# Will this change to a Trainium2 kernel pass its check?

The kernel runs 3 model parts in a row (gpt2xl, stablelm, starcoder3) on the 8 cores of one Trainium2 chip. It is written with Tile and Bass and kept as a source tree under src/, which a build step joins into one file. The check builds it, runs it in the instruction-level simulator with the race detector on, and compares the outputs with a reference. The source before the change passes.

## The change

~~~diff
--- a/src/common/exchange.py
+++ b/src/common/exchange.py
@@ -15,19 +15,21 @@
         sem = self.slot()
         inc = sum(self.cc.remote_dma_broadcast_einops(out, src, remote_sem=sem, sizes=sizes, **{kind: pattern}) for out, src in sends)
         self.cc.wait_inc(sem, inc, acquire=[out for out, _ in sends])
-    def to_rank0(self, out, src):
+    def to_rank0(self, out, *parts):
         cc, sem, m = self.cc, self.slot(), self.m
         peers = [get_cc_xor_peer_info(rank, rank) for rank in range(1, 8)]
         for arm in m.tc.SwitchCoreId([mybir.EngineType.Pool], n=256):
             rank = arm.logical % 8
             if rank:
                 peer = get_cc_xor_peer_info(arm.logical, rank, node_id_4=arm.node_id_4)
-                cc.remote_dma(out[rank], src, remote_sem=sem, pid=peer.peer_pid, routing_id=peer.peer_routing_id,
-                              dma_engine_mask=peer.peer_dma_mask)
+                for at, src in parts:
+                    cc.remote_dma(out[rank, at:at + src.shape[0]], src, remote_sem=sem, pid=peer.peer_pid,
+                                  routing_id=peer.peer_routing_id, dma_engine_mask=peer.peer_dma_mask)
             else:
                 cc.wait_entry_barrier(synchronizes=[out])
-                cc.wait_inc(sem, sum(p.peer_dma_mask.bit_count() for p in peers), acquire=[out[1:8]])
-        m.nc.sync.dma_start(out[0], src)
+                cc.wait_inc(sem, len(parts) * sum(p.peer_dma_mask.bit_count() for p in peers), acquire=[out[1:8]])
+        for at, src in parts:
+            m.nc.sync.dma_start(out[0, at:at + src.shape[0]], src)
 def opened(m, outs, sems):
     return m.tc.collective(replica_groups=CHIP, sems=sems, shared_outs=outs)
 
--- a/src/gpt2xl/config.py
+++ b/src/gpt2xl/config.py
@@ -6,11 +6,13 @@
 FF = 800
 FT = 7
 CHUNKS = [(n * 400, 400) for n in range(4)]
-OCHUNKS = [(0, 448), (448, 448), (896, 448), (1344, 256)]
-ROWS = 96
+ROWS = 112
+HALVES = (slice(0, 48), slice(64, 112))
 CUT = 7
 def place(b):
-    return (b - 2) % 6
+    return (b + 3) % 6
+def row(b):
+    return 16 * place(b) + 16 * (place(b) // 3)
 def krows(k):
     return min(128, D - 128 * k)
 def frows(f):
--- a/src/gpt2xl/exchanges.py
+++ b/src/gpt2xl/exchanges.py
@@ -1,20 +1,16 @@
 from src.gpt2xl import config as c
 def scatter_mix(m, x, half):
-    for blocks in ((0, 2), (2, 3)) if not half else ((0, 3),):
-        lo = 16 * c.place(3 * half + blocks[0])
-        hi = lo + 16 * (blocks[1] - blocks[0])
-        x.scatter("R (S a) i f -> S (i a) R f", (m.mixown[lo:hi, :, :], m.mix[half][:, blocks[0]:blocks[1], :]))
-def gather_h2(m, x):
-    for dst, src in zip(m.h2T, (m.h2own[:, 1, 0:c.CUT], m.h2own[:, 1, c.CUT:], m.h2own[:, 0])):
+    x.scatter("R (S a) i f -> S (i a) R f", (m.mixown[c.HALVES[1 - half]], m.mix[half]))
+def gather_h2(m, x, half):
+    own = m.h2own[half]
+    for dst, src in ((m.h2T[0], own[:, 0:c.CUT]), (m.h2T[1], own[:, c.CUT:])) if half else ((m.h2T[2], own),):
         x.gather("R p f -> S p R f", (dst.rearrange("p r k t -> p r (k t)"), src.rearrange("p k t -> p (k t)")))
 def scatter_part(m, x, b):
     x.scatter("R (S a) n -> S (R a) n", (m.recv[b], m.part[b % 2]))
-ROWS = ((64, (0, 1)), (0, (2, 3, 4, 5)))
 def send_y0(m, x, n):
-    lo, blocks = ROWS[n]
-    x.to_rank0(m.y0all[n], m.y0[lo:lo + 16 * len(blocks), :])
+    x.to_rank0(m.y0all[n], *(((0, m.y0[96:112, :]), (16, m.y0[0:48, :])) if n else ((0, m.y0[64:96, :]),)))
 def store_y0(m, n):
-    for i, b in enumerate(ROWS[n][1]):
+    for i, b in enumerate(((0, 1), (2, 3, 4, 5))[n]):
         m.nc.sync.dma_start(m.outs[0][128 * b:128 * b + 128, :].rearrange("(r a) n -> r a n", r=8), m.y0all[n][:, 16 * i:16 * i + 16, :],
                             cond=m.pid == 0, max_dma_last_dim=1600)
 
--- a/src/gpt2xl/finish.py
+++ b/src/gpt2xl/finish.py
@@ -4,7 +4,7 @@
 from src.gpt2xl import config as c
 ALU = mybir.AluOpType
 def run(m, s, blocks, banks, chunks, after=None):
-    lo, n = 16 * c.place(blocks[0]), 16 * len(blocks)
+    lo, n = c.row(blocks[0]), 16 * len(blocks)
     for i in range(0, len(chunks), 2):
         pair, use = chunks[i:i + 2], [banks[(i + g) % len(banks)] for g in range(2)]
         chains = [[(rows_of(m, 16 * j, n), m.recv[b][:, a:a + size]) for j, b in enumerate(blocks)] for a, size in pair]
--- a/src/gpt2xl/front.py
+++ b/src/gpt2xl/front.py
@@ -1,5 +1,6 @@
 from src.common import consts, warm
 from src.common.lines import section
+from src.gpt2xl import config as c
 from src.gpt2xl import head24, loads, norm1, pads, qkv, vectors
 ORDER = ("S0 S1 C0 S2 T0 C1 S3 T1 V0 C2 S4 T2 v0 V1 C3 S5 T3 v1 V2 C4 A0 v2 T4 C5 S6 A1 T5 C6 A2 T6 "
          "V3 v3 L V4 v4 B0 l V5 v5 B1 B2").split()
@@ -40,7 +41,7 @@
                     loads.out(m, s, centred[4], centred[5])
                     loads.mlp(m, s)
             elif step == "T6":
-                turned[b] = head24.turn(m, s, centred[b], m.xhat[0][0:96, :], m.bank[0:2], g_a)
+                turned[b] = head24.turn(m, s, centred[b], m.xhat[0][0:c.ROWS, :], m.bank[0:2], g_a)
             elif step[0] == "T":
                 turned[b], xhat_free[b] = norm1.turn(m, s, b, centred[b], g_a)
                 if b == 0:
--- a/src/gpt2xl/head24.py
+++ b/src/gpt2xl/head24.py
@@ -7,12 +7,13 @@
 ACT = mybir.ActivationFunctionType
 ALU = mybir.AluOpType
 AX = mybir.AxisListType
+N = c.ROWS
 def turn(m, s, mark, xhat, banks, cols):
     gains, biases = columns(m, 0, 13)
     ps = flip.transposes(m, s, xhat, [(128 * k, c.krows(k)) for k in range(c.KT)], banks, 8, mark)
     return flip.scaled(m, s, ps, lambda k: m.hTown[0:c.krows(k), k, :], gains, biases, cols, first=m.act)
 def project(m, s, bank, bias, *ready):
-    ps = bank.f32[0:96, 0:192]
+    ps = bank.f32[0:N, 0:192]
     mark = gemm.chain(m, s, ps, bank, [(m.hTown[:, k, :], m.w24[:, k, :]) for k in range(c.KT)], *ready)
     m.dve.wait(mark, bias)
     mark = m.dve.tick(m.nc.vector.tensor_tensor(m.qkv24, ps, m.b24, ALU.add))
@@ -20,25 +21,27 @@
     s.last(m.dve, m.qkv24, m.b24, bank.f32)
     return mark
 def split(m, s, bank, ready):
-    ps = bank.bf16[0:64, 0:192]
+    ps = bank.bf16[0:64, 0:2 * N]
     m.pe.wait(ready, *bank.freed)
     for i in range(2):
-        inst = m.nc.tensor.transpose(ps[:, 96 * i:96 * i + 96], m.qkv24[:, 64 * i:64 * i + 64], m.ident[0:96, 0:96])
+        inst = m.nc.tensor.transpose(ps[:, N * i:N * i + N], m.qkv24[:, 64 * i:64 * i + 64], m.ident[0:N, 0:N])
     mark = m.pe.tick(inst)
     s.last(m.pe, m.qkv24, m.ident, bank.f32)
-    flip.copied(m, s, m.act, m.kT24, ps[:, 96:192], mark, bank)
-    flip.copied(m, s, m.act, m.qT24[0:64, :], ps[:, 0:96], mark, bank)
+    flip.copied(m, s, m.act, m.kT24, ps[:, N:2 * N], mark, bank)
+    flip.copied(m, s, m.act, m.qT24[0:64, :], ps[:, 0:N], mark, bank)
 def gather(m, x):
     x.gather("R p t -> S p R t", (m.K24[0:64, :, :], m.kT24))
     x.gather("R p e -> S p R e", (m.V24[:, :, 0:64], m.qkv24[:, 128:192]))
 def load_tables(m, s):
-    own = np.array([128 * ((p + 2) % 6) + a for p in range(6) for a in range(16)], np.float32)
+    own = np.full(N, 1e6, np.float32)
+    for b in range(c.BLOCKS):
+        own[c.row(b):c.row(b) + 16] = 128 * b + np.arange(16)
     core = 16 * np.arange(8, dtype=np.float32)
     data = ((core[:, None] + own[None, :]).reshape(-1), (own[None, :] - core[:, None]).reshape(-1), own, core)
     keys, queries, rows, index = (m.nc.inline_tensor(t, name) for t, name in zip(data, ("t_keys", "t_queries", "t_rows", "t_core")))
-    marks = [m.stream.load(s, dst, [(dst, t[0:768][None, :].partition_broadcast(96))]) for dst, t in zip(m.tables, (keys, queries))]
-    marks.append(m.stream.load(s, m.bounds[0], [(m.bounds[0], rows[0:96][:, None])]))
-    marks.append(m.stream.load(s, m.bounds[1], [(m.bounds[1], index[bass.ds(m.pid, 1)][None, :].partition_broadcast(96))]))
+    marks = [m.stream.load(s, dst, [(dst, t[0:8 * N][None, :].partition_broadcast(N))]) for dst, t in zip(m.tables, (keys, queries))]
+    marks.append(m.stream.load(s, m.bounds[0], [(m.bounds[0], rows[0:N][:, None])]))
+    marks.append(m.stream.load(s, m.bounds[1], [(m.bounds[1], index[bass.ds(m.pid, 1)][None, :].partition_broadcast(N))]))
     return marks
 def masks(m, s, ready):
     g = m.nc.gpsimd
@@ -50,19 +53,19 @@
         m.pool.tick(g.tensor_scalar(m.masks24[i], m.tables[i], m.bounds[2 + i], NEVER, beyond, ALU.mult))
     s.last(m.pool, *m.bounds, *m.tables, *m.masks24)
 def attend(m, s, banks):
-    nc, one = m.nc, m.ident[0:96, 0:96]
+    nc, one, wide = m.nc, m.ident[0:N, 0:N], 4 * N
     marks = []
     for n in range(2):
-        ps = banks[n].f32[0:96, 0:384]
+        ps = banks[n].f32[0:N, 0:wide]
         m.pe.wait(*banks[n].freed)
         nc.tensor.matmul(ps, m.qT24, m.K24[:, 4 * n:4 * n + 4, :], start=True, stop=False)
-        m.dve.wait(m.pe.tick(nc.tensor.matmul(ps, one, m.masks24[0][:, 384 * n:384 * n + 384], start=False, stop=True)))
+        m.dve.wait(m.pe.tick(nc.tensor.matmul(ps, one, m.masks24[0][:, wide * n:wide * n + wide], start=False, stop=True)))
         marks.append(m.dve.tick(nc.vector.tensor_reduce(m.mx24[:, n:n + 1], ps, AX.X, ALU.max)))
         banks[n].freed = (marks[-1],)
     m.dve.wait(marks[-1])
     mark = m.dve.tick(nc.vector.tensor_reduce(m.negm24, m.mx24, AX.X, ALU.max, negate=True))
     s.last(m.dve, m.mx24, m.negm24, banks[0].f32, banks[1].f32)
-    row = banks[4].bf16[0:1, 512:608]
+    row = banks[4].bf16[0:1, 512:512 + N]
     m.pe.wait(mark, *banks[4].freed)
     m.act.wait(m.pe.tick(nc.tensor.transpose(row, m.negm24, one)))
     row = m.act.tick(nc.scalar.copy(m.qT24[64:65, :], row))
@@ -72,14 +75,14 @@
         bank = banks[2 + n]
         m.pe.wait(*bank.freed)
         for r in range(4):
-            nc.tensor.matmul(bank.f32[0:96, 96 * r:96 * r + 96], m.K24[:, 4 * n + r, :], m.qT24, start=not r, stop=False, skip_group_check=True)
-        mask = m.masks24[1][:, 384 * n:384 * n + 384]
-        m.act.wait(m.pe.tick(nc.tensor.matmul(bank.f32[0:96, 0:384], one, mask, start=False, stop=True, skip_group_check=True)))
+            nc.tensor.matmul(bank.f32[0:N, N * r:N * r + N], m.K24[:, 4 * n + r, :], m.qT24, start=not r, stop=False, skip_group_check=True)
+        mask = m.masks24[1][:, wide * n:wide * n + wide]
+        m.act.wait(m.pe.tick(nc.tensor.matmul(bank.f32[0:N, 0:wide], one, mask, start=False, stop=True, skip_group_check=True)))
         out = m.P24[:, 4 * n:4 * n + 4, :].rearrange("p r t -> p (r t)")
-        exps.append(m.act.tick(nc.scalar.activation(out, bank.f32[0:96, 0:384], ACT.Exp, scale=0.125)))
+        exps.append(m.act.tick(nc.scalar.activation(out, bank.f32[0:N, 0:wide], ACT.Exp, scale=0.125)))
         bank.freed = (exps[-1],)
     s.last(m.act, m.qT24, m.P24, *(b.f32 for b in banks[2:5]))
-    ps = banks[4].f32[0:96, 0:65]
+    ps = banks[4].f32[0:N, 0:65]
     m.pe.wait(*exps)
     for r in range(8):
         inst = nc.tensor.matmul(ps, m.P24[:, r, :], m.V24[:, r, :], start=r == 0, stop=r == 7)
--- a/src/gpt2xl/loads.py
+++ b/src/gpt2xl/loads.py
@@ -15,9 +15,10 @@
     return columns(m, s, m.wv, [(0, "w_v", 0, 192)])
 def head24(m, s):
     w = columns(m, s, m.w24, [(64 * i, name, 1536, 64) for i, name in enumerate(("w_q", "w_k", "w_v"))])
-    parts = [(m.xown[16 * c.place(b):16 * c.place(b) + 16, :], m.ins["gpt2xl_x"][bass.ds(m.pid * 16 + 128 * b, 16), :]) for b in range(c.BLOCKS)]
+    todo = [(c.row(b), b) for b in range(c.BLOCKS)] + [(48, 0)]
+    parts = [(m.xown[to:to + 16, :], m.ins["gpt2xl_x"][bass.ds(m.pid * 16 + 128 * b, 16), :]) for to, b in todo]
     x = m.stream.load(s, m.xown, parts)
-    parts = [(m.b24[:, 64 * i:64 * i + 64], m.ins["gpt2xl_" + name][1536:1600][None, :].partition_broadcast(96))
+    parts = [(m.b24[:, 64 * i:64 * i + 64], m.ins["gpt2xl_" + name][1536:1600][None, :].partition_broadcast(c.ROWS))
              for i, name in enumerate(("b_q", "b_k", "b_v"))]
     return w, x, m.stream.load(s, m.b24, parts)
 def out(m, s, *after):
@@ -28,7 +29,7 @@
     m.stream.load(s, m.wdn, tiled(m.wdn, w[0:768, :]))
     m.stream.load(s, m.wdn6, [(m.wdn6[32 * n:32 * n + 32, :], w[768:800, 400 * n:400 * n + 400]) for n in range(4)])
 def bias_out(m, s):
-    m.stream.load(s, m.rowb, [(m.rowb, m.ins["gpt2xl_b_o"][None, :].partition_broadcast(96))])
+    m.stream.load(s, m.rowb, [(m.rowb, m.ins["gpt2xl_b_o"][None, :].partition_broadcast(c.ROWS))])
 def bias_down(m, s):
-    m.stream.load(s, m.rowd, [(m.rowd, m.ins["gpt2xl_b_down"][None, :].partition_broadcast(96))])
+    m.stream.load(s, m.rowd, [(m.rowd, m.ins["gpt2xl_b_down"][None, :].partition_broadcast(c.ROWS))])
 
--- a/src/gpt2xl/norm2.py
+++ b/src/gpt2xl/norm2.py
@@ -4,21 +4,24 @@
 from src.gpt2xl.norm1 import columns
 ALU = mybir.AluOpType
 CUT = 900
-def run(m, s, stats_mark, banks):
-    st, mv = m.st[0][0:c.ROWS, :, :], m.mv[0][0:c.ROWS, :]
-    mark = norm.aggregate(m, s, st, mv, 4, stats_mark)
-    root, mark = norm.scales(m, s, mv, c.EPS, mark)
-    ready = [norm.centred(m, s, line, m.xhat2[:, a:b], m.xres[:, a:b], mv, one)
-             for line, a, b, one in ((m.dve, 0, CUT, root), (m.act, CUT, c.D, mark))]
-    m.pool.wait(mark)
-    pad = m.pool.tick(m.nc.gpsimd.memset(m.h2own[64:128, :, 12, :], 0.0))
-    s.last(m.pool, m.h2own)
+def pad(m, s):
+    m.pool.settle()
+    for t in m.h2own:
+        mark = m.pool.tick(m.nc.gpsimd.memset(t[64:128, 12, :], 0.0))
+    s.last(m.pool, *m.h2own)
+    return mark
+def centre(m, s, half, mark):
+    rows = c.HALVES[half]
+    st, mv, out, x = (t[rows] for t in (m.st[half], m.mv[half], m.xhat2, m.xres))
+    root, mark = norm.scales(m, s, mv, c.EPS, norm.aggregate(m, s, st, mv, 4, mark))
+    return [norm.centred(m, s, line, out[:, a:b], x[:, a:b], mv, one) for line, a, b, one in ((m.dve, 0, CUT, root), (m.act, CUT, c.D, mark))]
+def turn(m, s, half, banks, *ready):
     gains, biases = columns(m, 30, 43)
-    ps = flip.transposes(m, s, m.xhat2, [(128 * k, c.krows(k)) for k in range(c.KT)], banks, 9, *ready)
-    ps = [(t.rearrange("p (h t) -> p h t", h=2), mark, bank) for t, mark, bank in ps]
-    flip.scaled(m, s, ps, lambda k: m.h2own[0:c.krows(k), :, k, :], gains, biases, pad)
-def with_bias(m, s):
+    ps = flip.transposes(m, s, m.xhat2[c.HALVES[half]], [(128 * k, c.krows(k)) for k in range(c.KT)], banks, 7, *ready)
+    flip.scaled(m, s, ps, lambda k: m.h2own[half][0:c.krows(k), k, :], gains, biases)
+def with_bias(m, s, *read):
     m.pool.settle()
+    m.pool.wait(*read)
     mark = m.pool.tick(m.nc.gpsimd.tensor_tensor(m.xres, m.xres, m.rowd, ALU.add))
     s.last(m.pool, m.xres, m.rowd)
     return mark
--- a/src/gpt2xl/plan.py
+++ b/src/gpt2xl/plan.py
@@ -1,4 +1,4 @@
-from src.common.arena import F32
+from src.common.arena import BF16, F32
 from src.gpt2xl import config as c
 def place(m):
     p = m.arena.place
@@ -13,24 +13,24 @@
     m.xhat = [p(f"centred{i}", "F", 3072 + 3200 * i, [128, c.D]) for i in range(3)]
     m.PT = [p(f"PT{i}", "F", 7680 + 4608 * i, [128, 6, c.HALF]) for i in range(2)]
     m.mix = [p(f"mix{h}", "F", 16896 + 1536 * h, [128, 3, 192]) for h in range(2)]
-    m.mixown = p("mixown", "F", 0, [96, 8, 192])
-    m.mixT = p("mixT", "F", 4096, [128, c.KT, 96])
-    m.xhat2 = p("xhat2", "F", 7680, [96, c.D])
-    m.h2own = p("h2own", "F", 10880, [128, 2, c.KT, 48])
+    m.mixown = p("mixown", "F", 0, [c.ROWS, 8, 192])
+    m.mixT = [p(f"mixT{h}", "F", 4096 + 1248 * h, [128, c.KT, 48]) for h in range(2)]
+    m.xhat2 = p("xhat2", "F", 7680, [c.ROWS, c.D])
+    m.h2own = [p(f"h2own{h}", "F", 10880 + 1248 * h, [128, c.KT, 48]) for h in range(2)]
     m.part = [p(f"part{i}", "F", 4736 + 3200 * i, [128, c.D]) for i in range(2)]
     m.QT = [p(f"QT{h}", "G", 2304 * h, [128, c.SLOTS, c.HALF]) for h in range(2)]
     m.KTr = [p(f"KTr{h}", "G", 4608 + 2304 * h, [128, c.SLOTS, c.HALF]) for h in range(2)]
     m.V = p("V", "G", 9216, [128, c.BLOCKS, c.SLOTS, 65])
     m.hid = [p(f"hid{h}", "G", 5376 * h, [128, 6, c.HALF]) for h in range(2)]
     m.hid6 = [p(f"hid6{h}", "G", 5376 * h + 4608, [128, c.HALF]) for h in range(2)]
-    m.y0 = p("y0own", "G", 10752, [96, c.D])
-    m.xres = p("xres", "H", 0, [96, c.D], F32)
+    m.y0 = p("y0own", "G", 10752, [c.ROWS, c.D])
+    m.xres = p("xres", "H", 0, [c.ROWS, c.D], F32)
     m.wo = p("wo", "A", 0, [128, c.KT, c.D])
     m.wup = p("wup", "B", 0, [128, c.KT, c.FF])
     m.wdn = p("wdn", "B", 21504, [128, 6, c.D])
     m.wdn6 = p("wdn6", "B", 40704, [128, 400])
     m.wup6 = p("wup6", "F", 13408, [128, c.KT, 128])
-    m.rowd = p("rowd", "G", 10752, [96, c.D])
+    m.rowd = p("rowd", "G", 10752, [c.ROWS, c.D])
     m.stage1 = p("stage1", "H", 0, [26, 128])
     m.stage1b = p("stage1b", "H", 256, [3, 128])
     m.stage1c = p("stage1c", "H", 512, [33, 128])
@@ -42,21 +42,23 @@
     m.bv = p("bv", "K", 2528, [128, 192])
     last_head(m, p)
 def last_head(m, p):
-    m.xown = p("xown", "C", 0, [96, c.D])
-    m.rowb = p("rowb", "C", 3200, [96, c.D])
-    m.hTown = p("hTown", "C", 6400, [128, c.KT, 96])
-    m.b24 = p("b24", "C", 8896, [96, 192])
-    m.qkv24 = p("qkv24", "C", 9280, [96, 192])
-    m.kT24 = p("kT24", "C", 9664, [64, 96])
-    m.tables = [p(f"table{i}", "C", 9856 + 3072 * i, [96, 768], F32) for i in range(2)]
-    m.bounds = [p(f"bound{i}", "C", 16000 + 32 * i, [96, 1], F32) for i in range(4)]
-    m.masks24 = [p(f"mask24{i}", "C", 16128 + 1536 * i, [96, 768]) for i in range(2)]
-    m.K24 = p("K24", "C", 19200, [128, 8, 96])
-    m.V24 = p("V24", "C", 20736, [96, 8, 65])
-    m.qT24 = p("qT24", "C", 21792, [128, 96])
-    m.P24 = p("P24", "C", 21984, [96, 8, 96])
-    m.negm24 = p("negm24", "C", 23520, [96, 1])
-    m.mx24 = p("mx24", "C", 23552, [96, 2], F32)
-    m.rinv24 = p("rinv24", "C", 23584, [96, 1], F32)
-    m.mix24 = p("mix24", "C", 23616, [96, 64])
+    n, at = c.ROWS, 0
+    for name, shape, dtype in (
+            ("xown", [n, c.D], BF16), ("rowb", [n, c.D], BF16),
+            ("hTown", [128, c.KT, n], BF16), ("b24", [n, 192], BF16), ("qkv24", [n, 192], BF16), ("kT24", [64, n], BF16),
+            ("table0", [n, 8 * n], F32), ("table1", [n, 8 * n], F32), *((f"bound{i}", [n, 1], F32) for i in range(4)),
+            ("mask240", [n, 8 * n], BF16), ("mask241", [n, 8 * n], BF16),
+            ("mix24", [n, 64], BF16),
+            ("K24", [128, 8, n], BF16),
+            ("V24", [n, 8, 65], BF16), ("qT24", [128, n], BF16), ("P24", [n, 8, n], BF16),
+            ("negm24", [n, 1], BF16), ("mx24", [n, 2], F32), ("rinv24", [n, 1], F32)):
+        if name == "mix24":
+            at = max(at, 20480)
+        size = 4 if dtype == F32 else 2
+        for d in shape[1:]:
+            size *= d
+        setattr(m, name, p(name, "C", at, shape, dtype))
+        at += (size + 31) // 32 * 32
+    m.tables, m.masks24 = [m.table0, m.table1], [m.mask240, m.mask241]
+    m.bounds = [m.bound0, m.bound1, m.bound2, m.bound3]
 
--- a/src/gpt2xl/project.py
+++ b/src/gpt2xl/project.py
@@ -6,31 +6,30 @@
     m.pool.settle()
     m.pool.tick(m.nc.gpsimd.tensor_tensor(m.xres, m.xown, m.rowb, ALU.add))
     s.last(m.pool, m.xres, m.xown, m.rowb)
-def turned(m, s, banks):
-    nc, n = m.nc, c.ROWS
-    pad = m.dve.tick(nc.vector.memset(m.mixT[64:128, 12, :], 0.0))
-    s.last(m.dve, m.mixT)
-    flat = m.mixown.rearrange("p r f -> p (r f)")
+def turned(m, s, half, banks):
+    nc, rows, out, n = m.nc, c.HALVES[half], m.mixT[half], 48
+    pad = m.dve.tick(nc.vector.memset(out[64:128, 12, :], 0.0))
+    s.last(m.dve, out)
+    flat = m.mixown[rows].rearrange("p r f -> p (r f)")
     ps = flip.transposes(m, s, flat, [(128 * k, 128) for k in range(12)], banks, 8)
     last = banks[1].bf16[0:64, 4 * n:5 * n]
-    mark = m.pe.tick(nc.tensor.transpose(last, m.mix24, m.ident[0:n, 0:n]))
+    mark = m.pe.tick(nc.tensor.transpose(last, m.mix24[rows], m.ident[rows, rows]))
     s.last(m.pe, m.mix24, banks[1].f32)
-    a = flip.copied(m, s, m.dve, m.mixT[:, 0:8, :], banks[0].bf16[:, 0:8 * n].rearrange("p (k t) -> p k t", t=n), ps[0][1], banks[0])
-    b = flip.copied(m, s, m.act, m.mixT[:, 8:12, :], banks[1].bf16[:, 0:4 * n].rearrange("p (k t) -> p k t", t=n), mark, banks[1])
-    b = flip.copied(m, s, m.act, m.mixT[0:64, 12, :], last, mark, banks[1])
+    a = flip.copied(m, s, m.dve, out[:, 0:8, :], banks[0].bf16[:, 0:8 * n].rearrange("p (k t) -> p k t", t=n), ps[0][1], banks[0])
+    b = flip.copied(m, s, m.act, out[:, 8:12, :], banks[1].bf16[:, 0:4 * n].rearrange("p (k t) -> p k t", t=n), mark, banks[1])
+    b = flip.copied(m, s, m.act, out[0:64, 12, :], last, mark, banks[1])
     return a, b, pad
-def multiply(m, s, ready, banks):
-    nc = m.nc
-    for n, (a, size) in enumerate(c.OCHUNKS):
-        bank = banks[n]
-        ps = bank.f32[0:c.ROWS, 0:size]
-        pairs = [(m.mixT[:, k, :], m.wo[:, k, a:a + size]) for k in range(c.KT)]
-        m.dve.wait(gemm.chain(m, s, ps, bank, pairs, *ready))
-        mark = m.dve.tick(nc.vector.tensor_tensor(m.xres[:, a:a + size], ps, m.xres[:, a:a + size], ALU.add))
-        bank.freed = (mark,)
-        s.last(m.dve, bank.f32)
+def multiply(m, s, half, n, banks, *ready):
+    rows, pair = c.HALVES[half], c.CHUNKS[2 * n:2 * n + 2]
+    chains = [[(m.mixT[half][:, k, :], m.wo[:, k, a:a + size]) for k in range(c.KT)] for a, size in pair]
+    outs, read = gemm.beside(m, s, 48, 400, banks, chains, *ready)
+    m.dve.wait(read)
+    for g, (a, size) in enumerate(pair):
+        x = m.xres[rows, a:a + size]
+        mark = m.dve.tick(m.nc.vector.tensor_tensor(x, outs[g], x, ALU.add))
+        banks[g].freed = (mark,)
         m.dve.wait(mark)
-        mark = m.dve.tick(nc.vector.bn_stats(m.st[0][0:c.ROWS, n, :], m.xres[:, a:a + size]))
-    s.last(m.dve, m.xres, m.st[0])
+        mark = m.dve.tick(m.nc.vector.bn_stats(m.st[half][rows, 2 * n + g, :], x))
+    s.last(m.dve, m.xres, m.st[half], *(b.f32 for b in banks))
     return mark
 
--- a/src/schedule.py
+++ b/src/schedule.py
@@ -24,7 +24,7 @@
     front.start(m)
     vectors.first(m)
     consts.make(m)
-    scratch = m.mixT.rearrange("p k t -> p (k t)")
+    scratch = m.mixT[0].rearrange("p k t -> p (k t)")
     consts.pick(m, scratch[:, 0:128].rearrange("p (r a) -> p r a", r=8))
     constants3.pick8(m, scratch[:, 128:192].rearrange("p (r a) -> p r a", r=8))
     constants3.make(m)
@@ -44,21 +44,32 @@
     with section(m, "head24") as s:
         head24.attend(m, s, m.bank[0:5])
 def gpt2xl_middle(m, x):
-    with section(m, "project") as s:
-        mixT = project.turned(m, s, m.bank[0:2])
+    with section(m, "project1") as s:
+        pad = norm2.pad(m, s)
+        one = project.turned(m, s, 1, m.bank[0:2])
         keys3.load(m, s, m.Kn, "k_past", m.pe.mark())
-        hidden2.gate_weights(m, s)
         pads.repeated(m, s)
-        mark = project.multiply(m, s, mixT, m.bank[2:6])
-        norm2.run(m, s, mark, m.bank[6:8] + m.bank[0:2])
-    exchanges.gather_h2(m, x)
-    with section(m, "keys") as s:
-        norm2.with_bias(m, s)
-        keys3.turn(m, s, m.bank[2:6])
+        project.multiply(m, s, 1, 0, m.bank[2:4], *one)
+        zero = project.turned(m, s, 0, m.bank[6:8])
+        mark = project.multiply(m, s, 1, 1, m.bank[4:6])
+        ready = norm2.centre(m, s, 1, mark)
+        project.multiply(m, s, 0, 0, m.bank[0:2], *zero)
+        mark = project.multiply(m, s, 0, 1, m.bank[2:4])
+        norm2.turn(m, s, 1, m.bank[6:8], *ready, pad)
+    exchanges.gather_h2(m, x, 1)
+    with section(m, "project0") as s:
+        ready = norm2.centre(m, s, 0, mark)
+        keys3.turn(m, s, m.bank[0:4], range(7))
+        norm2.turn(m, s, 0, m.bank[6:8], *ready)
+        keys3.turn(m, s, m.bank[0:4], range(7, 9))
+        norm2.with_bias(m, s, *ready)
+    exchanges.gather_h2(m, x, 0)
 def gpt2xl_up(m):
     def loads_of_the_next(mark):
-        weights(m, s, [(m.wd2, "stablelm_w_down")], mark)
+        m.sp.wait(mark)
+        hidden2.gate_weights(m, s)
         hidden2.up_weights(m, s)
+        weights(m, s, [(m.wd2, "stablelm_w_down")])
         down2.load_selectors(m, s)
     with section(m, "up1") as s:
         up.run(m, s, 1, m.bank[0:4], ((0, 1, 2, 3), (4, 5, 6)), loads_of_the_next)
@@ -85,7 +96,7 @@
     exchanges.send_y0(m, x, 0)
 def ahead(m, x):
     low, high = m.bank[0:4], m.bank[4:8]
-    block(m, x, 5, high)
+    block(m, x, 2, high)
     with section(m, "ahead") as s:
         ready = ahead2.hidden(m, s, m.bank[0:3], lambda mark: project3.load(m, s, mark))
         first = ahead2.down(m, s, 0, (m.bank[3], m.bank[4]), ready)
@@ -95,9 +106,9 @@
     with section(m, "ahead_b") as s:
         second(s)
     enter3.gather_parts(m, x, 1)
-    block(m, x, 2, low, lambda s: (enter3.selectors(m, s), down2.select(m, s, m.hid2, slice(64, 192))))
-    block(m, x, 3, high)
-    block(m, x, 4, low)
+    block(m, x, 3, low, lambda s: (enter3.selectors(m, s), down2.select(m, s, m.hid2, slice(64, 192))))
+    block(m, x, 4, high)
+    block(m, x, 5, low)
     m.todo.add(hidden2.units(m, m.bank[5:8]) + down2.units(m, (m.bank[7], m.bank[5], m.bank[6])))
 def starcoder3_enter(m, x):
     with section(m, "rows3") as s:
@@ -115,7 +126,8 @@
     project3.scatter(m, x)
     down2.scatter_a(m, x)
     with section(m, "finish_b") as s:
-        finish.run(m, s, (2, 3, 4, 5), m.bank[0:4], c1.CHUNKS)
+        finish.run(m, s, (3, 4, 5), m.bank[0:4], c1.CHUNKS)
+        finish.run(m, s, (2,), m.bank[0:4], c1.CHUNKS)
         m.todo.fill(s)
     exchanges.send_y0(m, x, 1)
     with section(m, "backlog") as s:
@@ -169,7 +181,7 @@
         consts.turned(m, s, m.stage1c, m.cols1, 30, 33, m.bank[6])
         consts.turned(m, s, m.stage2, m.cols2, 0, 32, m.bank[7])
         constants3.gains(m, s, m.bank[5])
-    phase(m, 5, [m.mixown, m.K24, m.V24], gpt2xl_attention)
+    phase(m, 4, [m.mixown, m.K24, m.V24], gpt2xl_attention)
     phase(m, 3, m.h2T, gpt2xl_middle)
     gpt2xl_up(m)
     phase(m, 5, [*m.recv[0:2], m.h1A, m.h1B, m.y0all[0]], gpt2xl_down)
--- a/src/stablelm/down.py
+++ b/src/stablelm/down.py
@@ -49,7 +49,7 @@
              for g in range(4)]
     bank.freed = tuple(marks)
 def send(m, x):
-    x.to_rank0(m.y1all, m.y1)
+    x.to_rank0(m.y1all, (0, m.y1))
 def store(m):
     for to, n, src in ((0, 8, m.y1all[:, 0:8, :]), (64, 16, m.y1all[4:8, 8:24, :]), (128, 16, m.y1all[0:4, 8:24, :])):
         m.nc.sync.dma_start(m.outs[1][to:to + 64, :].rearrange("(r a) n -> r a n", a=n), src, cond=m.pid == 0, max_dma_last_dim=2048)
--- a/src/starcoder3/keys.py
+++ b/src/starcoder3/keys.py
@@ -4,9 +4,10 @@
     src = m.ins["starcoder3_" + name].rearrange("t g (p j) e -> p g t (j e)", j=c.NJ)
     parts = [(dst[:, 3 * g:3 * g + 3, :, :].rearrange("p t j e -> p t (j e)"), src[:, g, :, :]) for g in range(2)]
     return m.stream.load(s, dst, parts, *after)
-def turn(m, s, banks):
+def turn(m, s, banks, portions=range(9), *ready):
     flat, out = (t.rearrange("p a j e -> p (a j) e") for t in (m.Kn, m.KT3))
-    for n in range(9):
+    m.pe.wait(*ready)
+    for n in portions:
         bank, w = banks[n % len(banks)], min(8, 66 - 8 * n)
         m.pe.wait(*bank.freed)
         for i in range(w):
~~~

## Review

The change repacks the gpt2xl rows from 96 to 112, splits the projection and second norm into halves, and moves block order. First question: which tiles does src/gpt2xl/plan.py place in regions C, F, G, H, and at what offsets?

~~~text
$ cat -n src/gpt2xl/plan.py | sed -n '1,70p'
1	from src.common.arena import F32
2	from src.gpt2xl import config as c
3	def place(m):
4	    p = m.arena.place
5	    m.hT = [p(f"hT{h}", "D", h * 9984, [128, c.KT, c.HALF]) for h in range(2)]
6	    tiles = ((9984, c.CUT), (15360, c.KT - c.CUT), (0, c.KT))
7	    m.h2T = [p(f"h2T{i}", "D", at, [128, 8, n, 48]) for i, (at, n) in enumerate(tiles)]
8	    m.recv = [p(f"recv{b}", "D", at, [128, c.D]) for b, at in enumerate((9984, 13184, 0, 3200, 6400, 9600))]
9	    m.wqk = p("wqk", "E", 0, [128, c.KT, 384])
10	    m.wv = p("wv", "E", 9984, [128, c.KT, 192])
11	    m.w24 = p("w24", "E", 14976, [128, c.KT, 192])
12	    m.xt = [p(f"xt{b}", "A", 3200 * b, [128, c.D]) for b in range(c.BLOCKS)]
13	    m.xhat = [p(f"centred{i}", "F", 3072 + 3200 * i, [128, c.D]) for i in range(3)]
14	    m.PT = [p(f"PT{i}", "F", 7680 + 4608 * i, [128, 6, c.HALF]) for i in range(2)]
15	    m.mix = [p(f"mix{h}", "F", 16896 + 1536 * h, [128, 3, 192]) for h in range(2)]
16	    m.mixown = p("mixown", "F", 0, [96, 8, 192])
17	    m.mixT = p("mixT", "F", 4096, [128, c.KT, 96])
18	    m.xhat2 = p("xhat2", "F", 7680, [96, c.D])
19	    m.h2own = p("h2own", "F", 10880, [128, 2, c.KT, 48])
20	    m.part = [p(f"part{i}", "F", 4736 + 3200 * i, [128, c.D]) for i in range(2)]
21	    m.QT = [p(f"QT{h}", "G", 2304 * h, [128, c.SLOTS, c.HALF]) for h in range(2)]
22	    m.KTr = [p(f"KTr{h}", "G", 4608 + 2304 * h, [128, c.SLOTS, c.HALF]) for h in range(2)]
23	    m.V = p("V", "G", 9216, [128, c.BLOCKS, c.SLOTS, 65])
24	    m.hid = [p(f"hid{h}", "G", 5376 * h, [128, 6, c.HALF]) for h in range(2)]
25	    m.hid6 = [p(f"hid6{h}", "G", 5376 * h + 4608, [128, c.HALF]) for h in range(2)]
26	    m.y0 = p("y0own", "G", 10752, [96, c.D])
27	    m.xres = p("xres", "H", 0, [96, c.D], F32)
28	    m.wo = p("wo", "A", 0, [128, c.KT, c.D])
29	    m.wup = p("wup", "B", 0, [128, c.KT, c.FF])
30	    m.wdn = p("wdn", "B", 21504, [128, 6, c.D])
31	    m.wdn6 = p("wdn6", "B", 40704, [128, 400])
32	    m.wup6 = p("wup6", "F", 13408, [128, c.KT, 128])
33	    m.rowd = p("rowd", "G", 10752, [96, c.D])
34	    m.stage1 = p("stage1", "H", 0, [26, 128])
35	    m.stage1b = p("stage1b", "H", 256, [3, 128])
36	    m.stage1c = p("stage1c", "H", 512, [33, 128])
37	    m.st = [p(f"st{i}", "K", at, [128, 4, 6], F32) for i, at in enumerate((2304, 2112))]
38	    m.mv = [p(f"mv{i}", "K", at, [128, 4], F32) for i, at in enumerate((2400, 2208))]
39	    m.mx = [p(f"mx{i}", "K", at, [128, 3, 2], F32) for i, at in enumerate((1760, 1824))]
40	    m.negm = p("negm", "K", 2432, [128, c.SLOTS, c.BLOCKS])
41	    m.rinv = [p(f"rinv{i}", "K", at, [128, 3], F32) for i, at in enumerate((2496, 2240))]
42	    m.bv = p("bv", "K", 2528, [128, 192])
43	    last_head(m, p)
44	def last_head(m, p):
45	    m.xown = p("xown", "C", 0, [96, c.D])
46	    m.rowb = p("rowb", "C", 3200, [96, c.D])
47	    m.hTown = p("hTown", "C", 6400, [128, c.KT, 96])
48	    m.b24 = p("b24", "C", 8896, [96, 192])
49	    m.qkv24 = p("qkv24", "C", 9280, [96, 192])
50	    m.kT24 = p("kT24", "C", 9664, [64, 96])
51	    m.tables = [p(f"table{i}", "C", 9856 + 3072 * i, [96, 768], F32) for i in range(2)]
52	    m.bounds = [p(f"bound{i}", "C", 16000 + 32 * i, [96, 1], F32) for i in range(4)]
53	    m.masks24 = [p(f"mask24{i}", "C", 16128 + 1536 * i, [96, 768]) for i in range(2)]
54	    m.K24 = p("K24", "C", 19200, [128, 8, 96])
55	    m.V24 = p("V24", "C", 20736, [96, 8, 65])
56	    m.qT24 = p("qT24", "C", 21792, [128, 96])
57	    m.P24 = p("P24", "C", 21984, [96, 8, 96])
58	    m.negm24 = p("negm24", "C", 23520, [96, 1])
59	    m.mx24 = p("mx24", "C", 23552, [96, 2], F32)
60	    m.rinv24 = p("rinv24", "C", 23584, [96, 1], F32)
61	    m.mix24 = p("mix24", "C", 23616, [96, 64])
~~~

The printed lines give the old tiles: region C held last_head up to mix24 at 23616, F held mixown, mixT, xhat2, h2own. Hazard one: the larger C packing may meet a foreign tile. Which sections does src/schedule.py hold, and where do the middle phase and its loads stand before the change?

~~~text
$ cat -n src/schedule.py | sed -n '1,80p'
1	from concourse import mybir
2	from src.common import consts, exchange, warm
3	from src.common.lines import section
4	from src.common.stream import tiled
5	from src.gpt2xl import attention, down, exchanges, finish, front, head24, loads, norm2, pads, project, up, vectors
6	from src.gpt2xl import config as c1
7	from src.stablelm import ahead as ahead2
8	from src.stablelm import config as c2
9	from src.stablelm import down as down2
10	from src.stablelm import enter as enter2
11	from src.stablelm import hidden as hidden2
12	from src.starcoder3 import constants as constants3
13	from src.starcoder3 import enter as enter3
14	from src.starcoder3 import keys as keys3
15	from src.starcoder3 import output as output3
16	from src.starcoder3 import project as project3
17	from src.starcoder3 import rotary as rotary3
18	from src.starcoder3 import scores as scores3
19	from src.starcoder3 import values as values3
20	def weights(m, s, names, *after):
21	    for dst, name in names:
22	        m.stream.load(s, dst, tiled(dst, m.ins[name]), *after)
23	def prologue(m):
24	    front.start(m)
25	    vectors.first(m)
26	    consts.make(m)
27	    scratch = m.mixT.rearrange("p k t -> p (k t)")
28	    consts.pick(m, scratch[:, 0:128].rearrange("p (r a) -> p r a", r=8))
29	    constants3.pick8(m, scratch[:, 128:192].rearrange("p (r a) -> p r a", r=8))
30	    constants3.make(m)
31	    pads.first(m)
32	def gpt2xl_attention(m, x):
33	    head24.gather(m, x)
34	    state = ({}, {}, {})
35	    attention.run_a(m, state)
36	    exchanges.scatter_mix(m, x, 0)
37	    attention.run_b(m, state)
38	    exchanges.scatter_mix(m, x, 1)
39	    with section(m, "own") as s:
40	        project.residual(m, s)
41	        constants3.signed_sine(m, s)
42	    with section(m, "b_down") as s:
43	        loads.bias_down(m, s)
44	    with section(m, "head24") as s:
45	        head24.attend(m, s, m.bank[0:5])
46	def gpt2xl_middle(m, x):
47	    with section(m, "project") as s:
48	        mixT = project.turned(m, s, m.bank[0:2])
49	        keys3.load(m, s, m.Kn, "k_past", m.pe.mark())
50	        hidden2.gate_weights(m, s)
51	        pads.repeated(m, s)
52	        mark = project.multiply(m, s, mixT, m.bank[2:6])
53	        norm2.run(m, s, mark, m.bank[6:8] + m.bank[0:2])
54	    exchanges.gather_h2(m, x)
55	    with section(m, "keys") as s:
56	        norm2.with_bias(m, s)
57	        keys3.turn(m, s, m.bank[2:6])
58	def gpt2xl_up(m):
59	    def loads_of_the_next(mark):
60	        weights(m, s, [(m.wd2, "stablelm_w_down")], mark)
61	        hidden2.up_weights(m, s)
62	        down2.load_selectors(m, s)
63	    with section(m, "up1") as s:
64	        up.run(m, s, 1, m.bank[0:4], ((0, 1, 2, 3), (4, 5, 6)), loads_of_the_next)
65	def block(m, x, b, banks, before=None):
66	    with section(m, f"down{b}") as s:
67	        if before:
68	            before(s)
69	        down.run(m, s, b, banks)
70	    exchanges.scatter_part(m, x, b)
71	def gpt2xl_down(m, x):
72	    low, high = m.bank[0:4], m.bank[4:8]
73	    block(m, x, 0, high)
74	    block(m, x, 1, low)
75	    with section(m, "up0") as s:
76	        up.run(m, s, 0, high, [(f,) for f in range(3)])
77	        mark = finish.run(m, s, (0, 1), low, c2.STATS, enter2.statistics(m, s))
78	        centred = enter2.centre(m, s, mark)
79	        down2.residual(m, s, centred[0])
80	        down2.select(m, s, m.hidA, slice(0, 64))
~~~

How are zones sized in src/common/arena.py, and is an overlap detected or allowed?

~~~text
$ cat -n src/common/arena.py | sed -n '1,50p'
1	from concourse import mybir
2	BF16, F32 = mybir.dt.bfloat16, mybir.dt.float32
3	P = 128
4	SLAB = 212_800
5	ZONE = dict(
6	    A=0,
7	    B=41_600,
8	    C=84_800,
9	    D=129_856,
10	    E=149_824,
11	    F=166_720,
12	    G=186_688,
13	    H=202_112,
14	    K=208_512,
15	)
16	class Bank:
17	    def __init__(self, nc, n):
18	        self.f32 = nc.alloc_psum_tensor(f"bank{n}", [P, 512], F32)[:]
19	        self.bf16 = self.f32.bitcast(BF16)
20	        self.freed = ()
21	class Arena:
22	    def __init__(self, nc):
23	        self.nc = nc
24	        self.base = (nc.sbuf_base + 31) // 32 * 32
25	        self.slab = nc.alloc_sbuf_tensor("slab", [P, SLAB], mybir.dt.uint8)
26	        self.bank = [Bank(nc, n) for n in range(8)]
27	        self.whole = {b.f32.tensor.name: b.f32 for b in self.bank}
28	    def place(self, name, zone, at, shape, dtype=BF16):
29	        size = 4 if dtype == F32 else 2
30	        for n in shape[1:]:
31	            size *= n
32	        start = ZONE[zone] + at
33	        assert start % 32 == 0 and start + size <= SLAB, (name, start, size)
34	        t = self.nc.alloc_sbuf_tensor_at(name, list(shape), dtype, offset=self.base + start)[:]
35	        self.whole[t.tensor.name] = t
36	        return t
~~~

How do Line and Section in src/common/lines.py order one engine after another, and what does Section.last promise across sections?

~~~text
$ cat -n src/common/lines.py | sed -n '1,70p'
1	from contextlib import contextmanager
2	class Line:
3	    def __init__(self, m, name, engine, step=1):
4	        self.name, self.e, self.sem, self.step = name, engine, m.tc.alloc_semaphore("line_" + name), step
5	        self.n, self.seen, self.part = 0, {}, None
6	    def tick(self, inst):
7	        inst.then_inc(self.sem, self.step)
8	        self.n += self.step
9	        return self, self.n, self.part
10	    def wait(self, *marks):
11	        for mark in marks:
12	            if mark is None or mark[2] != self.part or self.seen.get(mark[0].name, 0) >= mark[1]:
13	                continue
14	            self.seen[mark[0].name] = mark[1]
15	            self.e.wait_ge(mark[0].sem, mark[1])
16	    def mark(self):
17	        return self, self.n, self.part
18	    def settle(self):
19	        self.wait(self.mark())
20	class Section:
21	    def __init__(self, m, serial):
22	        self.m, self.ends, self.serial = m, {}, serial
23	    def last(self, line, *tensors):
24	        for t in tensors:
25	            name = t.tensor.name
26	            self.ends.setdefault(name, [self.m.arena.whole[name], {}])[1][line.name] = (line, line.n)
27	    def fill(self, done):
28	        for t, by in self.ends.values():
29	            for line, n in by.values():
30	                done.setdefault((line.sem, n), []).append(t)
31	        for line in self.m.lines:
32	            if line.n:
33	                done.setdefault((line.sem, line.n), [])
34	@contextmanager
35	def section(m, name):
36	    done, s = {}, Section(m, m.sections)
37	    m.sections += 1
38	    for line in m.lines:
39	        line.n, line.seen, line.part = 0, {}, s.serial
40	    with m.tc.tile_critical(name=name, done=done):
41	        yield s
42	        s.fill(done)
43	def make(m):
44	    nc = m.nc
45	    m.sections = 0
46	    m.pe, m.act, m.dve, m.pool, m.sp = (
47	        Line(m, n, e) for n, e in (("pe", nc.tensor), ("act", nc.scalar), ("dve", nc.vector), ("pool", nc.gpsimd), ("sp", nc.sync)))
48	    m.lines = [m.pe, m.act, m.dve, m.pool, m.sp]
~~~

The new project.multiply uses gemm.beside with rows 48 and two banks. How does beside in src/common/gemm.py place its chains, and what do outs and read mean?

~~~text
$ cat -n src/common/gemm.py | sed -n '1,60p'
1	from concourse import mybir
2	def chain(m, s, out, bank, pairs, *ready, later=None):
3	    m.pe.wait(*ready, *bank.freed)
4	    n = len(pairs)
5	    for k, (lhsT, rhs, *at) in enumerate(pairs):
6	        m.pe.wait(*(later or {}).get(k, ()))
7	        to = out[:, at[0]:at[0] + rhs.shape[-1]] if at else out
8	        inst = m.nc.tensor.matmul(to, lhsT, rhs, start=k == 0, stop=k == n - 1)
9	    mark = m.pe.tick(inst)
10	    _listed(m, s, [bank], pairs)
11	    return mark
12	def _listed(m, s, banks, pairs):
13	    seen = set()
14	    for t in (*(bank.f32 for bank in banks), *(t for pair in pairs for t in pair[:2])):
15	        if t.tensor.name not in seen:
16	            seen.add(t.tensor.name)
17	            s.last(m.pe, t)
18	def twins(m, s, rows, cols, bank, pairs, *ready, later=None):
19	    parts = [bank.f32[a:a + rows, 0:cols] for a in (0, 64)]
20	    m.pe.wait(*ready, *bank.freed)
21	    n = len(pairs)
22	    for k, (lhsT, rhs) in enumerate(pairs):
23	        m.pe.wait((later or {}).get(k))
24	        inst = m.nc.tensor.matmul(parts[k % 2], lhsT, rhs, start=k < 2, stop=k >= n - 2, tile_position=(0, 64 * (k % 2)))
25	    mark = m.pe.tick(inst)
26	    _listed(m, s, [bank], pairs)
27	    return parts, mark
28	def beside(m, s, rows, cols, banks, chains, *ready, later=None):
29	    outs = [bank.f32[a:a + rows, 0:cols] for bank, a in zip(banks, (0, 64))]
30	    m.pe.wait(*ready, *banks[0].freed, *banks[1].freed)
31	    for k in range(max(map(len, chains))):
32	        m.pe.wait((later or {}).get(k))
33	        for g in range(2):
34	            for lhsT, rhs, *at in chains[g][k:k + 1]:
35	                a = at[0] if at else 0
36	                inst = m.nc.tensor.matmul(outs[g][:, a:a + rhs.shape[-1]], lhsT, rhs, start=k == 0, stop=k == len(chains[g]) - 1,
37	                                          tile_position=(lhsT.start_partition(), 64 * g))
38	    mark = m.pe.tick(inst)
39	    _listed(m, s, banks, [*chains[0], *chains[1]])
40	    return outs, mark
41	def summed(m, s, out, low, high, tmp, mark, bank):
42	    m.act.wait(mark)
43	    a = m.act.tick(m.nc.scalar.copy(tmp, low))
44	    m.dve.wait(a)
45	    d = m.dve.tick(m.nc.vector.tensor_tensor(out, tmp, high, mybir.AluOpType.add))
46	    bank.freed = (a, d)
47	    s.last(m.act, tmp, bank.f32)
48	    s.last(m.dve, out, tmp, bank.f32)
~~~

The files show one gap-free slab of zones, marks that hold only inside one section, and beside using partitions 0 and 64 of two banks. Open hazard: block 2 now lands recv2 at D 0 before the ahead section. Which stablelm tiles lie in D?

~~~text
$ cat -n src/stablelm/plan.py | sed -n '1,45p'
1	from src.common.arena import F32
2	from src.stablelm import config as c
3	def place(m):
4	    p = m.arena.place
5	    m.wg = p("wg", "C", 0, [128, c.KT, 640])
6	    m.wu = p("wu", "C", 20480, [128, c.KT, 640])
7	    m.wgu = p("wgu", "C", 40960, [128, c.KT, 128])
8	    m.wd2 = p("wd2", "A", 0, [128, c.FT, c.D])
9	    m.sel = p("sel", "G", 14976, [96, c.NA + c.NB])
10	    m.xhatl = p("xhatl", "E", 8192, [96, c.D])
11	    m.gained = p("gained", "E", 12288, [128, 256], F32)
12	    m.h1own = p("h1own", "G", 13952, [128, 2, c.KT, 16])
13	    m.h1sel = p("h1sel", "F", 4096, [128, c.KT, 16])
14	    m.h1A = p("h1A", "E", 0, [128, 8, 256])
15	    m.h1B = p("h1B", "E", 4096, [128, 8, 256])
16	    m.siluA = p("siluA", "G", 5376, [128, c.FT, c.NA], F32)
17	    m.hidA = p("hidA", "F", 11136, [128, c.FT, c.NA])
18	    m.partA = [p(f"partA{n}", "F", 2048 * n, [64, c.D // 2]) for n in range(2)]
19	    m.recvA = p("recvA", "F", 12672, [64, c.D])
20	    m.hid2 = p("hid2", "G", 5376, [128, c.FT, c.NB])
21	    m.silu = [p(f"silu{i}", "G", 6912 + 512 * i, [128, c.NB], F32) for i in range(2)]
22	    m.part2 = [p(f"part2{n}", "G", 2048 * n, [128, 1024]) for n in range(2)]
23	    m.recvB = p("recvB", "E", 8192, [128, c.D])
24	    m.y1 = p("y1own", "C", 0, [24, c.D])
25	    m.st2 = p("st2", "K", 1824, [96, 5, 6], F32)
26	    m.mv2 = p("mv2", "K", 2272, [96, 4], F32)
~~~

What does src/stablelm/ahead.py read in hidden and down, between the first block of the ahead phase and the later three?

~~~text
$ cat -n src/stablelm/ahead.py | sed -n '1,60p'
1	from concourse import mybir
2	from src.common import flip, gemm
3	from src.stablelm import config as c
4	ACT = mybir.ActivationFunctionType
5	ALU = mybir.AluOpType
6	def tiles(m, s, weights, bank, first=0, after_first=None):
7	    for f, w in enumerate(weights, first):
8	        for k in range(c.KT):
9	            inst = m.nc.tensor.matmul(bank.f32[:, c.NA * f:c.NA * f + c.NA], w[:, k, :], m.h1A[:, 0:4, 16 * k:16 * k + 16],
10	                                      start=k == 0, stop=k == c.KT - 1)
11	        if after_first and f == first:
12	            after_first(m.pe.tick(inst))
13	    return m.pe.tick(inst)
14	def hidden(m, s, banks, after_first):
15	    act, dve, cols = m.nc.scalar, m.nc.vector, [slice(128 * f, 128 * f + 128) for f in range(5)]
16	    gates, *ups = (bank.f32[:, 0:384].rearrange("p (f t) -> p f t", t=c.NA) for bank in banks)
17	    m.pe.wait(*banks[0].freed, *banks[1].freed, *banks[2].freed)
18	    ready = tiles(m, s, [m.wg[:, :, a] for a in cols] + [m.wgu], banks[0], after_first=after_first)
19	    m.act.wait(ready)
20	    act.activation(m.siluA[:, 0:5, :], gates[:, 0:5, :], ACT.Silu)
21	    a = m.act.tick(act.activation(m.siluA[0:64, 5, :], gates[0:64, 5, :], ACT.Silu))
22	    m.dve.wait(a, ready)
23	    dve.tensor_tensor(m.hidA[0:64, 5, :], m.siluA[0:64, 5, :], gates[64:128, 5, :], ALU.mult)
24	    marks = []
25	    for lo, hi, bank, up in ((0, 3, banks[1], ups[0]), (3, 5, banks[2], ups[1])):
26	        m.dve.wait(tiles(m, s, [m.wu[:, :, a] for a in cols[lo:hi]], bank, lo))
27	        marks.append(m.dve.tick(dve.tensor_tensor(m.hidA[:, lo:hi, :], m.siluA[:, lo:hi, :], up[:, lo:hi, :], ALU.mult)))
28	        bank.freed = (marks[-1],)
29	    banks[0].freed = (a, marks[0])
30	    s.last(m.pe, m.h1A, m.wg, m.wu, m.wgu, *(b.f32 for b in banks))
31	    s.last(m.act, m.siluA, banks[0].f32)
32	    s.last(m.dve, m.siluA, m.hidA, *(b.f32 for b in banks))
33	    return marks
34	def down(m, s, n, banks, ready):
35	    chains = [[(m.hidA[0:c.drows(f), f, :], m.wd2[0:c.drows(f), f, a:a + 512]) for f in range(c.FT)] for a in (1024 * n, 1024 * n + 512)]
36	    outs, mark = gemm.beside(m, s, c.NA, 512, banks, chains, ready[0], later={3: ready[1]})
37	    def follow(s):
38	        for g, line in enumerate((m.dve, m.act)):
39	            flip.copied(m, s, line, m.partA[n][:, 512 * g:512 * g + 512], outs[g], mark, banks[g])
40	    return follow
~~~

Which outputs and semaphore counts does src/schedule.py give each phase, and in which phase may remote writes into recv2 to recv5 begin?

~~~text
$ cat -n src/schedule.py | sed -n '158,200p'
158	    output3.store(m)
159	def phase(m, sems, outs, *stages):
160	    with exchange.opened(m, outs, sems) as cc:
161	        x = exchange.Phase(m, cc)
162	        for stage in stages:
163	            stage(m, x)
164	        assert x.used == sems, x.used
165	def run(m):
166	    prologue(m)
167	    front.run(m)
168	    with section(m, "vectors") as s:
169	        consts.turned(m, s, m.stage1c, m.cols1, 30, 33, m.bank[6])
170	        consts.turned(m, s, m.stage2, m.cols2, 0, 32, m.bank[7])
171	        constants3.gains(m, s, m.bank[5])
172	    phase(m, 5, [m.mixown, m.K24, m.V24], gpt2xl_attention)
173	    phase(m, 3, m.h2T, gpt2xl_middle)
174	    gpt2xl_up(m)
175	    phase(m, 5, [*m.recv[0:2], m.h1A, m.h1B, m.y0all[0]], gpt2xl_down)
176	    phase(m, 15, [*m.recv[2:6], m.p16, m.p8, m.q72, m.kn, m.vn, m.mixall, m.recvA, m.recvB, m.y0all[1], m.y1all, m.y2],
177	          ahead, lambda m, x: starcoder3_attend(m, x, *starcoder3_enter(m, x)), starcoder3_leave)
~~~

How does src/common/exchange.py order remote writes with local readers, and how does the wait in to_rank0 count increments before the change?

~~~text
$ cat -n src/common/exchange.py | sed -n '1,50p'
1	from concourse import mybir
2	from concourse.replica_groups import get_cc_xor_peer_info
3	CHIP = [list(range(8))]
4	class Phase:
5	    def __init__(self, m, cc):
6	        self.m, self.cc, self.used = m, cc, 0
7	    def slot(self):
8	        self.used += 1
9	        return self.cc.sems[self.used - 1]
10	    def gather(self, pattern, *sends, **sizes):
11	        self._send("repeat", pattern, sends, sizes)
12	    def scatter(self, pattern, *sends, **sizes):
13	        self._send("rearrange", pattern, sends, sizes)
14	    def _send(self, kind, pattern, sends, sizes):
15	        sem = self.slot()
16	        inc = sum(self.cc.remote_dma_broadcast_einops(out, src, remote_sem=sem, sizes=sizes, **{kind: pattern}) for out, src in sends)
17	        self.cc.wait_inc(sem, inc, acquire=[out for out, _ in sends])
18	    def to_rank0(self, out, src):
19	        cc, sem, m = self.cc, self.slot(), self.m
20	        peers = [get_cc_xor_peer_info(rank, rank) for rank in range(1, 8)]
21	        for arm in m.tc.SwitchCoreId([mybir.EngineType.Pool], n=256):
22	            rank = arm.logical % 8
23	            if rank:
24	                peer = get_cc_xor_peer_info(arm.logical, rank, node_id_4=arm.node_id_4)
25	                cc.remote_dma(out[rank], src, remote_sem=sem, pid=peer.peer_pid, routing_id=peer.peer_routing_id,
26	                              dma_engine_mask=peer.peer_dma_mask)
27	            else:
28	                cc.wait_entry_barrier(synchronizes=[out])
29	                cc.wait_inc(sem, sum(p.peer_dma_mask.bit_count() for p in peers), acquire=[out[1:8]])
30	        m.nc.sync.dma_start(out[0], src)
31	def opened(m, outs, sems):
32	    return m.tc.collective(replica_groups=CHIP, sems=sems, shared_outs=outs)
~~~

h1A and h1B lie in E, recv2 to recv5 open in one phase behind its entry barrier, so block 2 going first overwrites nothing the ahead section reads. Phase sems 4 and 3 match. Next: how does finish.py use rows, banks and partitions?

~~~text
$ cat -n src/gpt2xl/finish.py | sed -n '1,45p'
1	from concourse import mybir
2	from src.common import gemm
3	from src.common.consts import rows_of
4	from src.gpt2xl import config as c
5	ALU = mybir.AluOpType
6	def run(m, s, blocks, banks, chunks, after=None):
7	    lo, n = 16 * c.place(blocks[0]), 16 * len(blocks)
8	    for i in range(0, len(chunks), 2):
9	        pair, use = chunks[i:i + 2], [banks[(i + g) % len(banks)] for g in range(2)]
10	        chains = [[(rows_of(m, 16 * j, n), m.recv[b][:, a:a + size]) for j, b in enumerate(blocks)] for a, size in pair]
11	        outs, read = gemm.beside(m, s, n, 512, use, chains)
12	        for g, (a, size) in enumerate(pair):
13	            m.dve.wait(read)
14	            out, x = m.y0[lo:lo + n, a:a + size], m.xres[lo:lo + n, a:a + size]
15	            mark = m.dve.tick(m.nc.vector.tensor_tensor(out, x, outs[g][:, 0:size], ALU.add))
16	            use[g].freed = (mark,)
17	            s.last(m.dve, use[g].f32, m.xres, m.y0)
18	            if after:
19	                mark = after(i + g, a, size, mark)
20	    return mark
~~~

What do the masks and the attention in src/gpt2xl/head24.py assume about rows 48 to 63 and about the widths of banks?

~~~text
$ cat -n src/gpt2xl/head24.py | sed -n '36,100p'
36	    core = 16 * np.arange(8, dtype=np.float32)
37	    data = ((core[:, None] + own[None, :]).reshape(-1), (own[None, :] - core[:, None]).reshape(-1), own, core)
38	    keys, queries, rows, index = (m.nc.inline_tensor(t, name) for t, name in zip(data, ("t_keys", "t_queries", "t_rows", "t_core")))
39	    marks = [m.stream.load(s, dst, [(dst, t[0:768][None, :].partition_broadcast(96))]) for dst, t in zip(m.tables, (keys, queries))]
40	    marks.append(m.stream.load(s, m.bounds[0], [(m.bounds[0], rows[0:96][:, None])]))
41	    marks.append(m.stream.load(s, m.bounds[1], [(m.bounds[1], index[bass.ds(m.pid, 1)][None, :].partition_broadcast(96))]))
42	    return marks
43	def masks(m, s, ready):
44	    g = m.nc.gpsimd
45	    m.pool.wait(*ready)
46	    for i, (op, beyond) in enumerate(((ALU.add, ALU.is_gt), (ALU.subtract, ALU.is_lt))):
47	        m.pool.settle()
48	        m.pool.tick(g.tensor_tensor(m.bounds[2 + i], m.bounds[0], m.bounds[1], op))
49	        m.pool.settle()
50	        m.pool.tick(g.tensor_scalar(m.masks24[i], m.tables[i], m.bounds[2 + i], NEVER, beyond, ALU.mult))
51	    s.last(m.pool, *m.bounds, *m.tables, *m.masks24)
52	def attend(m, s, banks):
53	    nc, one = m.nc, m.ident[0:96, 0:96]
54	    marks = []
55	    for n in range(2):
56	        ps = banks[n].f32[0:96, 0:384]
57	        m.pe.wait(*banks[n].freed)
58	        nc.tensor.matmul(ps, m.qT24, m.K24[:, 4 * n:4 * n + 4, :], start=True, stop=False)
59	        m.dve.wait(m.pe.tick(nc.tensor.matmul(ps, one, m.masks24[0][:, 384 * n:384 * n + 384], start=False, stop=True)))
60	        marks.append(m.dve.tick(nc.vector.tensor_reduce(m.mx24[:, n:n + 1], ps, AX.X, ALU.max)))
61	        banks[n].freed = (marks[-1],)
62	    m.dve.wait(marks[-1])
63	    mark = m.dve.tick(nc.vector.tensor_reduce(m.negm24, m.mx24, AX.X, ALU.max, negate=True))
64	    s.last(m.dve, m.mx24, m.negm24, banks[0].f32, banks[1].f32)
65	    row = banks[4].bf16[0:1, 512:608]
66	    m.pe.wait(mark, *banks[4].freed)
67	    m.act.wait(m.pe.tick(nc.tensor.transpose(row, m.negm24, one)))
68	    row = m.act.tick(nc.scalar.copy(m.qT24[64:65, :], row))
69	    exps = []
70	    m.pe.wait(row)
71	    for n in range(2):
72	        bank = banks[2 + n]
73	        m.pe.wait(*bank.freed)
74	        for r in range(4):
75	            nc.tensor.matmul(bank.f32[0:96, 96 * r:96 * r + 96], m.K24[:, 4 * n + r, :], m.qT24, start=not r, stop=False, skip_group_check=True)
76	        mask = m.masks24[1][:, 384 * n:384 * n + 384]
77	        m.act.wait(m.pe.tick(nc.tensor.matmul(bank.f32[0:96, 0:384], one, mask, start=False, stop=True, skip_group_check=True)))
78	        out = m.P24[:, 4 * n:4 * n + 4, :].rearrange("p r t -> p (r t)")
79	        exps.append(m.act.tick(nc.scalar.activation(out, bank.f32[0:96, 0:384], ACT.Exp, scale=0.125)))
80	        bank.freed = (exps[-1],)
81	    s.last(m.act, m.qT24, m.P24, *(b.f32 for b in banks[2:5]))
82	    ps = banks[4].f32[0:96, 0:65]
83	    m.pe.wait(*exps)
84	    for r in range(8):
85	        inst = nc.tensor.matmul(ps, m.P24[:, r, :], m.V24[:, r, :], start=r == 0, stop=r == 7)
86	    m.dve.wait(m.pe.tick(inst))
87	    m.dve.wait(m.dve.tick(nc.vector.reciprocal(m.rinv24, ps[:, 64:65])))
88	    banks[4].freed = (m.dve.tick(nc.vector.tensor_scalar(m.mix24, ps[:, 0:64], m.rinv24, None, ALU.mult)),)
89	    s.last(m.pe, m.qT24, m.K24, m.V24, m.P24, m.ident, m.negm24, *m.masks24, *(b.f32 for b in banks))
90	    s.last(m.dve, m.rinv24, m.mix24, banks[4].f32)
~~~

attend fits: 4 times 112 is 448 f32 columns of the 512 in a bank, and finish.py takes its bank set per call. Does rows_of in src/common/consts.py serve 16 and 48 rows?

~~~text
$ cat -n src/common/consts.py | sed -n '1,60p'
1	from concourse import mybir
2	ALU = mybir.AluOpType
3	NEVER = -1e30
4	def make(m):
5	    g = m.nc.gpsimd
6	    g.memset(m.ident, 1.0)
7	    g.affine_select(m.ident, m.ident, [[-1, 128]], ALU.is_equal, 0.0, base=0, channel_multiplier=1)
8	    g.memset(m.mask_qk, 0.0)
9	    g.affine_select(m.mask_qk, m.mask_qk, [[-1, 128]], ALU.is_ge, NEVER, base=0, channel_multiplier=1)
10	    g.memset(m.mask_kq, 0.0)
11	    g.affine_select(m.mask_kq, m.mask_kq, [[1, 128]], ALU.is_ge, NEVER, base=0, channel_multiplier=-1)
12	    g.memset(m.ones, 1.0)
13	    g.memset(m.minus_half, -0.5)
14	    g.memset(m.zeros, 0.0)
15	    m.nc.scalar.activation(m.warm, m.minus_half, mybir.ActivationFunctionType.Exp)
16	def rows(queue, stage, vector, at, n):
17	    full = n // 128
18	    queue.dma_start(stage[at:at + full, :], vector[0:full * 128].rearrange("(r c) -> r c", c=128))
19	    if n % 128:
20	        queue.dma_start(stage[at + full:at + full + 1, 0:n % 128], vector[full * 128:n][None, :])
21	def columns(m, stage, cols, n, bank):
22	    nc = m.nc
23	    nc.tensor.transpose(m.bank[bank].bf16[:, 0:n], stage[0:n, :], m.ident[0:n, 0:n])
24	    nc.vector.tensor_copy(cols[:, 0:n], m.bank[bank].bf16[:, 0:n])
25	def turned(m, s, stage, cols, at, n, bank, *ready):
26	    ps = bank.bf16[:, 0:n]
27	    m.pe.wait(*ready, *bank.freed)
28	    m.dve.wait(m.pe.tick(m.nc.tensor.transpose(ps, stage[0:n, :], m.ident[0:n, 0:n])))
29	    mark = m.dve.tick(m.nc.vector.tensor_copy(cols[:, at:at + n], ps))
30	    bank.freed = (mark,)
31	    s.last(m.pe, stage, m.ident, bank.f32)
32	    s.last(m.dve, cols, bank.f32)
33	    return mark
34	def pick(m, stage):
35	    nc = m.nc
36	    nc.gpsimd.memset(stage, 1.0)
37	    nc.gpsimd.affine_select(stage, stage, [[-16, 8], [-1, 16]], ALU.is_equal, 0.0, base=0, channel_multiplier=1)
38	    nc.vector.memset(m.pick, 0.0)
39	    nc.vector.tensor_reduce(m.pick[:, 48:64], stage.rearrange("p r a -> p a r"), mybir.AxisListType.X, ALU.max)
40	def rows_of(m, first, n):
41	    return m.pick[:, 48 - first:48 - first + n]
~~~

consts.py line 39 fills columns 48 to 64 of pick, and line 41 slices n columns from 48 - first. The width of pick is not in these lines, but the source before the change already takes 64 rows at offsets 0 to 48, so rows_of serves 48 rows at offsets 0, 16, 32 and 16 rows at 0. The increment of one remote_dma was not read and stays open.

## Verdict

1. The change uses 112 rows with a gap at 48 to 63, halves the projection and second norm, puts block 2 before 3, 4, 5, and sends y0 in parts.
2. Zone F: h2own ends at 10880 + 2 × 1248 = 13376, below wup6 at 13408. In C the last head meets wg and wu, loaded in up1, a later section; the listings in Section.last order them. Four score tiles take 448 of 512 bank columns.
3. Gap rows: xown gets copies of block 0, and key position 1e6 masks them for real queries. The halves slice past mixown's unwritten rows.
4. Halves: marks a, b, pad and bank.freed guard mixT and PSUM. with_bias waits for both centred reads of half 0; half 1's reads are in the earlier section.
5. Block 2: recv2 is at D 0, while h1A and h1B are in E. The entry barrier of the phase covers recv2 to recv5.
6. Semaphore slots: attention 2 + 2 = 4, middle 2 + 1 = 3.
7. to_rank0 sends once per part and multiplies the awaited count by the number of parts, on one slot; only the second y0 send has two parts, the first and the stablelm send have one. The wait is for the full sum, so no subset meets it. The increment per send and any limit on 16 or 48 rows were not read; this is the heaviest open risk and likely holds, as the old count used the same mask bits.
8. The result is likely a pass.

Forecast: passes.

## The check

~~~text
tile_stack_gpt2xl_stablelm_starcoder3.py: 46 modules, 1847 lines
Relative error of output 0 in the simulator: 3.959e-03
Relative error of output 1 in the simulator: 5.808e-03
Relative error of output 2 in the simulator: 6.412e-03
1 passed
~~~

## What the pass rests on

The check passed, with errors of 3.959e-03, 5.808e-03 and 6.412e-03. Section project0 now holds both the centred reads of xres of half 0 and the in-place bias addition. Which lines of the changed src/gpt2xl/norm2.py order the addition after these reads?

~~~text
$ cat -n src/gpt2xl/norm2.py | sed -n '1,32p'
1	from concourse import mybir
2	from src.common import flip, norm
3	from src.gpt2xl import config as c
4	from src.gpt2xl.norm1 import columns
5	ALU = mybir.AluOpType
6	CUT = 900
7	def pad(m, s):
8	    m.pool.settle()
9	    for t in m.h2own:
10	        mark = m.pool.tick(m.nc.gpsimd.memset(t[64:128, 12, :], 0.0))
11	    s.last(m.pool, *m.h2own)
12	    return mark
13	def centre(m, s, half, mark):
14	    rows = c.HALVES[half]
15	    st, mv, out, x = (t[rows] for t in (m.st[half], m.mv[half], m.xhat2, m.xres))
16	    root, mark = norm.scales(m, s, mv, c.EPS, norm.aggregate(m, s, st, mv, 4, mark))
17	    return [norm.centred(m, s, line, out[:, a:b], x[:, a:b], mv, one) for line, a, b, one in ((m.dve, 0, CUT, root), (m.act, CUT, c.D, mark))]
18	def turn(m, s, half, banks, *ready):
19	    gains, biases = columns(m, 30, 43)
20	    ps = flip.transposes(m, s, m.xhat2[c.HALVES[half]], [(128 * k, c.krows(k)) for k in range(c.KT)], banks, 7, *ready)
21	    flip.scaled(m, s, ps, lambda k: m.h2own[half][0:c.krows(k), k, :], gains, biases)
22	def with_bias(m, s, *read):
23	    m.pool.settle()
24	    m.pool.wait(*read)
25	    mark = m.pool.tick(m.nc.gpsimd.tensor_tensor(m.xres, m.xres, m.rowd, ALU.add))
26	    s.last(m.pool, m.xres, m.rowd)
27	    return mark
~~~

Line 24 is m.pool.wait(*read), and line 23 settles Pool alone. What does the check report when line 24 is absent?

In section project0, norm2.centre lets DVE read xres columns 0 to 900 and ACT read columns 900 to 1600 of rows 0 to 48, then norm2.with_bias lets Pool add rowd to xres in place. Line 24 of src/gpt2xl/norm2.py makes Pool wait for both reads. Pool itself produced the marks that start those reads, so m.pool.settle() at line 23 does not cover them. Without line 24 the Pool write is unordered with the DVE and ACT reads, and the race detector should name a data race on xres.

~~~diff
--- a/src/gpt2xl/norm2.py
+++ b/src/gpt2xl/norm2.py
@@ -21,7 +21,6 @@
     flip.scaled(m, s, ps, lambda k: m.h2own[half][0:c.krows(k), k, :], gains, biases)
 def with_bias(m, s, *read):
     m.pool.settle()
-    m.pool.wait(*read)
     mark = m.pool.tick(m.nc.gpsimd.tensor_tensor(m.xres, m.xres, m.rowd, ALU.add))
     s.last(m.pool, m.xres, m.rowd)
     return mark
~~~

The build should succeed and the simulator should stop with a RaceCondition on xres, between the Pool tensor_tensor of with_bias at line 25 and a centred read by ACT or DVE.

~~~text
tile_stack_gpt2xl_stablelm_starcoder3.py: 46 modules, 1846 lines
E   concourse.bass_interp.WorkerRaceCondition: Worker process crashed during simulation: 1 (exit code 1), 2 (exit code 1), 3 (exit code 1), 6 (exit code 1), 8 (exit code 1)
E   Worker 1 raised bass_rust.RaceCondition: Single-core race (core 0)
E   WRITE(timed_kernel/xres_150) without proper synchronization with prior op READ(timed_kernel/xres_150) which is DVE instruction #176, but this WRITE is only synchronized with DVE instructions through #175.
E   Prior Instruction I-1840 : DVE TensorScalarPtr wait:S[line_pe]>=118 out=[dt.bfloat16@timed_kernel/xhat2_135_set:[[1600, 48], [1, 900]]] in=[dt.float32@timed_kernel/xres_150_set:[[1600, 48], [1, 900]], dt.float32@timed_kernel/mv0_162_set:[[4, 48], [1, 1]], dt.float32@timed_kernel/mv0_162_set+2:[[4, 48], [1, 1]]] op0=AluOpType.subtract reverse0=False op1=AluOpType.mult reverse1=False apply_transpose=False is_tensor_scalar_addr=False is_scalar_tensor_tensor=False is_tensor_tensor_scan=False negate_second_output=False  update:S[line_dve]++1 layer=timed_kernel
E   Current Instruction I-1961 :  PL TensorTensor wait:S[line_pe]>=118 out=[dt.float32@timed_kernel/xres_150_set:[[1600, 112], [1, 1600]]] in=[dt.float32@timed_kernel/xres_150_set:[[1600, 112], [1, 1600]], dt.bfloat16@timed_kernel/rowd_156_set:[[1600, 112], [1, 1600]]] op=AluOpType.add  update:S[line_pool]++1 layer=timed_kernel
E   Prior READ AP: PhysicalAccessPattern(ap=[[1600, 48], [1, 900]], offset=0, dtype=dt.float32, dynamic_ap_info=None, memref='timed_kernel/xres_150', memsetref='timed_kernel/xres_150_set', shape_register=None, bass_ap=None)
E   Current WRITE AP: PhysicalAccessPattern(ap=[[1600, 112], [1, 1600]], offset=0, dtype=dt.float32, dynamic_ap_info=None, memref='timed_kernel/xres_150', memsetref='timed_kernel/xres_150_set', shape_register=None, bass_ap=None)
E   Shadow view of prior READ:1094
E   Shadow view of current WRITE:779
E   Prior Instruction Traceback:
E     File "test_sim_stack_gpt2xl_stablelm_starcoder3.py", line 1161, in test_tile_stack_gpt2xl_stablelm_starcoder3
E       _rtest()
E     File "test_sim_stack_gpt2xl_stablelm_starcoder3.py", line 867, in test_tile_stack_gpt2xl_stablelm_starcoder3
E       _ret = tile_stack_gpt2xl_stablelm_starcoder3_kernel(tc, ins, outs)
E     File "src/main.py:30, in tile_stack_gpt2xl_stablelm_starcoder3_kernel
E       schedule__run(m)
E     File "src/schedule.py:185, in schedule__run
E       schedule__phase(m, 3, m.h2T, schedule__gpt2xl_middle)
E     File "src/schedule.py:175, in schedule__phase
E       stage(m, x)
E     File "src/schedule.py:61, in schedule__gpt2xl_middle
E       ready = gpt2xl_norm2__centre(m, s, 0, mark)
E     File "src/gpt2xl/norm2.py:17, in gpt2xl_norm2__centre
E       return [common_norm__centred(m, s, line, out[:, a:b], x[:, a:b], mv, one) for line, a, b, one in ((m.dve, 0, gpt2xl_norm2__CUT, root), (m.act, gpt2xl_norm2__CUT, gpt2xl_config__D, mark))]
E     File "src/common/norm.py:35, in common_norm__centred
E       inst = m.nc.vector.tensor_scalar(out, src, mv[:, 0:1], mv[:, 2:3], common_norm__ALU.subtract, common_norm__ALU.mult)
E   Current Instruction Traceback:
E     File "test_sim_stack_gpt2xl_stablelm_starcoder3.py", line 1161, in test_tile_stack_gpt2xl_stablelm_starcoder3
E       _rtest()
E     File "test_sim_stack_gpt2xl_stablelm_starcoder3.py", line 867, in test_tile_stack_gpt2xl_stablelm_starcoder3
E       _ret = tile_stack_gpt2xl_stablelm_starcoder3_kernel(tc, ins, outs)
E     File "src/main.py:30, in tile_stack_gpt2xl_stablelm_starcoder3_kernel
E       schedule__run(m)
E     File "src/schedule.py:185, in schedule__run
E       schedule__phase(m, 3, m.h2T, schedule__gpt2xl_middle)
E     File "src/schedule.py:175, in schedule__phase
E       stage(m, x)
E     File "src/schedule.py:65, in schedule__gpt2xl_middle
E       gpt2xl_norm2__with_bias(m, s, *ready)
E     File "src/gpt2xl/norm2.py:24, in gpt2xl_norm2__with_bias
E       mark = m.pool.tick(m.nc.gpsimd.tensor_tensor(m.xres, m.xres, m.rowd, gpt2xl_norm2__ALU.add))
E   caused by RuntimeError: in instruction I-1961: OpDebugInfo(OpDebugInfoData { op_name: None, tensorizer_id: None, filename: Some("tile_stack_gpt2xl_stablelm_starcoder3.py"), lineno: Some(866), bass_funcname: Some("gpt2xl_norm2__with_bias"), kernel_name: Some("test_tile_stack_gpt2xl_stablelm_starcoder3:timed_kernel"), 
E   (The other workers' errors are in this exception's `raised`, and on stderr.)
1 failed
~~~

## Why

In src/gpt2xl/norm2.py, with_bias lets Pool add rowd to xres in place, while centre lets DVE and ACT read rows 0 to 48 of xres in the same section, project0. The changed kernel passed with m.pool.wait(*read) at line 24. With that line removed, the run stopped with a RaceCondition on xres: the Pool write was synchronized with DVE only through #175, and the read was #176. That bears out the wait for the DVE read. The runs do not isolate the ACT read, the 112-row layout, the block order or the two-part y0 send.

In these runs, the in-place addition held where each centred read of xres stood in an earlier section or had its mark awaited by Pool, and raced where a DVE read shared its section without that wait.

Read before the verdict: src/gpt2xl/plan.py:1-70, src/schedule.py:1-80, src/common/arena.py:1-50, src/common/lines.py:1-70, src/common/gemm.py:1-60, src/stablelm/plan.py:1-45, src/stablelm/ahead.py:1-60, src/schedule.py:158-200, src/common/exchange.py:1-50, src/gpt2xl/finish.py:1-45, src/gpt2xl/head24.py:36-100, src/common/consts.py:1-60.
